# Will this change to a Trainium2 kernel pass its check?

The kernel runs 3 model parts in a row (bitnet, griffin, tinyllama) on the 8 cores of one Trainium2 chip. It is written with Tile and Bass and kept as a source tree under src/, which a build step joins into one file. The check builds it, runs it in the instruction-level simulator with the race detector on, and compares the outputs with a reference. The source before the change passes.

## The change

~~~diff
--- a/src/bitnet/attention.py
+++ b/src/bitnet/attention.py
@@ -45,8 +45,11 @@
         nmx, total, inv = (sm[:, j, 5 * self.c + self.i : 5 * self.c + self.i + 1] for j in range(3))
         nc.vector.reduce_max(nmx, s, axis=self.k.X, negate=True)
         nc.scalar.activation(self.p, s, ACT.Exp, bias=nmx, accum_out=total)
-        nc.vector.reciprocal(inv, total)
-        nc.gpsimd.tensor_scalar_mul(self.p, self.p, inv)
+        self.sums = total, inv
+    def normalize(self):
+        total, inv = self.sums
+        self.k.nc.vector.reciprocal(inv, total)
+        self.k.nc.gpsimd.tensor_scalar_mul(self.p, self.p, inv)
     def turn(self):
         nc, a = self.k.nc, self.k.arena
         ps = a.bank("tp", (OWN, 4, OWN), BF16)
@@ -75,6 +78,8 @@
         if step < len(tiles):
             tiles[step].scores()
             tiles[step].softmax()
+        if 0 <= step - 1 < len(tiles):
+            tiles[step - 1].normalize()
         if 0 <= step - LAG_TURN < len(tiles):
             tiles[step - LAG_TURN].turn()
         if 0 <= step - LAG_MIX:
@@ -82,7 +87,7 @@
             tiles[done].mix()
             if done % 5 == 4:
                 c = done // 5
-                landed.append(k.landing.data(c, 8 * MIX))
+                landed.append(k.landing.data(f"b_mix{c}", 8 * MIX))
                 by_core = landed[c].rearrange("p (r n) -> p r n", r=8)
                 k.exchange.gather((by_core, k.arena[f"b_mix{c}"][:], "R p n -> S p R n"))
     return landed
--- a/src/bitnet/mlp.py
+++ b/src/bitnet/mlp.py
@@ -1,6 +1,6 @@
 from src.bitnet.config import D, EPS, FFC, FFR, KC, MAIN, OWN, REM0, TC
 from src.common.layout import chunks, in_blocks, in_runs, own_columns
-from src.common.mm import ACT, chain, side_by_side
+from src.common.mm import ACT, chain
 from src.common.norms import rstd_from_sums
 from src.common.sums import added, partial
 def load(k):
@@ -11,10 +11,15 @@
         k.stream.load(a["b_wgu"][:, 16:, j, :], in_blocks(w[REM0:, :]), packet=2 * FFC)
 def load_down(k):
     a, w = k.arena, k.ins["bitnet_w_down"]
-    k.nc.gpsimd.memset(a["b_wdr"][:32, :], 0.0)
+    k.nc.gpsimd.memset(a["b_wdr"][:], 0.0)
     for m in range(3):
         k.stream.load(a["b_wd"][:, m, :], w[m * 128 : (m + 1) * 128, :])
     k.stream.load(a["b_wdr"][16:64, :], w[384:FFC, :])
+def pair_up(k):
+    for j in range(2):
+        k.nc.gpsimd.tensor_copy(k.arena["b_wgur"][:, :, j, :], k.arena["b_wgu"][:, :, j, FFC - 64 :])
+    for c in range(2):
+        k.nc.gpsimd.memset(k.arena[f"b_hidr{c}"][64:, :], 0.0)
 def scales(k, c, sums):
     nc, a = k.nc, k.arena
     ps = a.bank("misc", (128, 512))
@@ -34,7 +39,7 @@
     nc.vector.tensor_mul(r3, r3, rs)
 def gated(k, dst, c, turn, gate, up, n):
     nc, a = k.nc, k.arena
-    relu, act = (a["b_gated"][:n, turn % 3, j, :] for j in range(2))
+    relu, act = (a["b_gated"][:n, turn % 2, j, :] for j in range(2))
     nc.scalar.activation(relu, gate, ACT.Relu)
     nc.vector.tensor_mul(act, relu, up)
     nc.vector.tensor_mul(relu, relu, a[f"b_r3{c}"][:n, 1, :])
@@ -46,24 +51,22 @@
     def group(m):
         gate, up = (a.bank("acc", (128, TC)) for _ in range(2))
         for j, ps in enumerate((gate, up)):
-            chain(nc, ps[:], ((w[:, i, j, m * 128 : (m + 1) * 128], rhs[i]) for i in range(KC)))
+            last = chain(nc, ps[:], ((w[:, i, j, m * 128 : (m + 1) * 128], rhs[i]) for i in range(KC)))
         if m == 0:
             scales(k, c, sums)
+            k.stream.hold(last)
         gated(k, a[f"b_hid{c}"][:, m, :], c, m, gate[:], up[:], 128)
     def last():
         ps = a.bank("acc", (128, TC))
-        side_by_side(
-            nc,
-            [ps[64 * j : 64 * j + 64, :] for j in range(2)],
-            [[(w[:, i, j, FFC - 64 : FFC], rhs[i]) for j in range(2)] for i in range(KC)],
-        )
+        pairs = a["b_wgur"][:].rearrange("p i j n -> p i (j n)")
+        chain(nc, ps[:], ((pairs[:, i, :], rhs[i]) for i in range(KC)))
         up = a["b_gated"][64:128, 0, 1, :]
         nc.scalar.copy(up, ps[64:128, :])
         relu, act = a["b_gated"][:64, 0, 0, :], a["b_gated"][:64, 1, 0, :]
         nc.scalar.activation(relu, ps[:64, :], ACT.Relu)
         nc.vector.tensor_mul(act, relu, up)
         nc.vector.tensor_mul(relu, relu, a[f"b_r3{c}"][:64, 1, :])
-        nc.vector.tensor_mul(a[f"b_hidr{c}"][:], act, relu)
+        nc.vector.tensor_mul(a[f"b_hidr{c}"][:64], act, relu)
     return [lambda m=m: group(m) for m in range(3)] + [last]
 def down(k, c):
     a = k.arena
@@ -72,10 +75,10 @@
         return [(w[:, m, cols], hid[:, m, :]) for m in range(3)] + [(wr[:, cols], hidr[:])]
     main = lambda g: terms(slice(g // 2 * MAIN + g % 2, g // 2 * MAIN + MAIN, 2))
     rest = lambda g: terms(slice(REM0 + g * 128, REM0 + (g + 1) * 128))
-    part, partr = a[f"b_part{c}"], a[f"b_partr{c}"]
+    part, partr = a["b_part"], a["b_partr"]
     partial(k, part[:], 16, main)
     partial(k, partr[:], 4, rest)
-    landed = k.landing.data(c, 16 * TC + 8 * OWN)
+    landed = k.landing.data(f"b_sum{c}", 16 * TC + 8 * OWN)
     by_core = lambda ap: ap.rearrange("p (s n) -> p s n", s=8)
     k.exchange.scatter(
         (by_core(landed[:, : 16 * TC]), by_core(part[:]), "R p S n -> S p R n"),
@@ -84,8 +87,8 @@
     return landed
 def finish(k, c, landed):
     nc, a = k.nc, k.arena
-    ps = added(k, landed[:, : 16 * TC], 2)
-    nc.vector.tensor_add(a[f"b_y{c}"][:], ps[:].rearrange("p (m t) -> p m t", m=2), a[f"b_x1{c}"][:])
-    ps = added(k, landed[:, 16 * TC :], 1)
-    nc.vector.tensor_add(a[f"b_yr{c}"][:], ps[:], a[f"b_x1r{c}"][:])
+    rest = added(k, landed[:, 16 * TC :], 1)
+    main = added(k, landed[:, : 16 * TC], 2)
+    nc.vector.tensor_add(a[f"b_y{c}"][:], main[:].rearrange("p (m t) -> p m t", m=2), a[f"b_x1{c}"][:])
+    nc.vector.tensor_add(a[f"b_yr{c}"][:], rest[:], a[f"b_x1r{c}"][:])
 
--- a/src/bitnet/plan.py
+++ b/src/bitnet/plan.py
@@ -34,14 +34,17 @@
         Buf("b_xrr", (128, 2 * OWN), BF16, B_QKV, B_WO),
         Buf("b_wgu", (128, KC, 2, FFC), BF16, B_QKV, B_MLP),
         Buf("b_wd", (128, 3, D), BF16, B_QKV, B_MLP),
-        Buf("b_wdr", (64, D), BF16, B_QKV, B_MLP),
-        Buf("b_gated", (128, 3, 2, TC), F32, B_MLP, B_MLP),
+        Buf("b_wdr", (128, D), BF16, B_QKV, B_MLP),
+        Buf("b_wgur", (128, KC, 2, 64), BF16, B_ATT, B_MLP),
+        Buf("b_gated", (128, 2, 2, TC), F32, B_MLP, B_MLP),
+        Buf("b_part", (128, 8 * 2 * TC), BF16, B_MLP, G_IN),
+        Buf("b_partr", (128, 8 * OWN), BF16, B_MLP, G_IN),
     ]
     for c in "01":
         out += [
             Buf("b_mix" + c, (128, MIX), BF16, B_ATT, B_MLP),
-            Buf("b_x1" + c, (128, 2, TC), F32, B_WO, B_DOWN),
-            Buf("b_x1r" + c, (128, OWN), F32, B_WO, B_DOWN),
+            Buf("b_x1" + c, (128, 2, TC), F32, B_WO, G_IN),
+            Buf("b_x1r" + c, (128, OWN), F32, B_WO, G_IN),
             Buf("b_sq" + c, (128, 2, TC), BF16, B_WO, B_MLP),
             Buf("b_sqr" + c, (128, OWN), BF16, B_WO, B_MLP),
             Buf("b_xg" + c, (128, 2, TC), BF16, B_WO, B_DOWN),
@@ -49,9 +52,7 @@
             Buf("b_st" + c, (1, TC + OWN), F32, B_WO, B_DOWN),
             Buf("b_r3" + c, (128, 2, TC), F32, B_MLP, B_MLP),
             Buf("b_hid" + c, (128, 3, TC), BF16, B_MLP, B_MLP),
-            Buf("b_hidr" + c, (64, TC), BF16, B_MLP, B_MLP),
-            Buf("b_part" + c, (128, 8 * 2 * TC), BF16, B_MLP, G_IN),
-            Buf("b_partr" + c, (128, 8 * OWN), BF16, B_MLP, G_IN),
+            Buf("b_hidr" + c, (128, TC), BF16, B_ATT, B_MLP),
             Buf("b_y" + c, (128, 2, TC), BF16, B_MLP, G_MLP),
             Buf("b_yr" + c, (128, OWN), BF16, B_MLP, G_IN),
             Buf("b_ytok" + c, (OWN, 2, MAIN), BF16, B_DOWN, G_GATE),
--- a/src/bitnet/proj.py
+++ b/src/bitnet/proj.py
@@ -35,7 +35,7 @@
     nc.vector.tensor_scalar_mul(a[f"b_xgr{c}"][:], x1r[:], k.rows.col("b_gmr"))
 def hand_out(k, c):
     nc, a = k.nc, k.arena
-    landed = k.landing.data(c, 16 * TC + 8 * OWN)
+    landed = k.landing.data(f"b_x1{c}", 16 * TC + 8 * OWN)
     k.exchange.gather(
         share(landed[:, : 16 * TC], a[f"b_xg{c}"][:]),
         (landed[:, 16 * TC :].rearrange("p (r t) -> p r t", r=8), a[f"b_xgr{c}"][:], "R p t -> S p R t"),
--- a/src/common/arena.py
+++ b/src/common/arena.py
@@ -44,10 +44,14 @@
         self.bufs = {b.name: b for b in bufs}
         assert len(self.bufs) == len(bufs), "two buffers share a name"
         self.offsets = place(bufs)
-        self.tiles = {}
+        self.tiles, self.stage = {}, 0
+    def enter(self, stage):
+        assert stage > self.stage
+        self.stage = stage
     def __getitem__(self, name):
+        b = self.bufs[name]
+        assert b.first <= self.stage <= b.last, f"{name}: stages {b.first} to {b.last}, used in {self.stage}"
         if name not in self.tiles:
-            b = self.bufs[name]
             self.tiles[name] = self.sbuf.tile(list(b.shape), b.dtype, name=name, offset=self.offsets[name])
         return self.tiles[name]
     def bank(self, tag, shape, dtype=mybir.dt.float32):
--- a/src/common/exchange.py
+++ b/src/common/exchange.py
@@ -3,7 +3,7 @@
 from src.common.cores import CORES, GROUP
 POOL = [mybir.EngineType.Pool]
 SETS = 40
-UNSETTLED = 3
+UNSETTLED = 2
 ENGINES = 8
 PHYSICAL = {(arm.node_id_4, arm.logical): int(arm) % 128 for arm in (ArmIdentity(i, n=512) for i in range(512))}
 class Exchange:
--- a/src/common/landing.py
+++ b/src/common/landing.py
@@ -2,22 +2,23 @@
 from src.common.consts import ALWAYS
 from src.common.cores import BF16, F32
 SLOT = 3200
-SLOTS = 3
 STATS = 240
+SLOTS = {
+    "b_mix0": "a0", "b_x10": "a1", "b_sum0": "a2", "g_x0": "a0", "g_u0": "a1", "g_ts0": "a2", "g_x10": "a0", "g_sum0": "a1",
+    "b_mix1": "b0", "b_x11": "b1", "b_sum1": "b0", "g_x1": "b1", "g_u1": "b0", "g_ts1": "a1", "g_x11": "b0", "g_sum1": "b1",
+    "t_x": "b0", "t_mix": "b1", "t_y": "b0",
+}
 def buffers():
-    out = [Buf(f"l_data{c}{s}", (128, SLOT), BF16, *ALWAYS) for c in range(2) for s in range(SLOTS)]
+    out = [Buf("l_" + s, (128, SLOT), BF16, *ALWAYS) for s in sorted(set(SLOTS.values()))]
     return out + [Buf(f"l_stat{c}{s}", (8, STATS), F32, *ALWAYS) for c in range(2) for s in range(2)]
 class Landing:
     def __init__(self, k):
         self.k, self.turn = k, {}
     def aps(self):
         return [self.k.arena[b.name][:] for b in buffers()]
-    def data(self, c, width):
-        return self._next("data", c, SLOTS)[:, :width]
+    def data(self, name, width):
+        return self.k.arena["l_" + SLOTS[name]][:, :width]
     def stats(self, c, width):
-        return self._next("stat", c, 2)[:, :width]
-    def _next(self, kind, c, slots):
-        turn = self.turn.get((kind, c), -1) + 1
-        self.turn[kind, c] = turn
-        return self.k.arena[f"l_{kind}{c}{turn % slots}"]
+        turn = self.turn[c] = self.turn.get(c, -1) + 1
+        return self.k.arena[f"l_stat{c}{turn % 2}"][:, :width]
 
--- a/src/common/mm.py
+++ b/src/common/mm.py
@@ -4,7 +4,8 @@
 def chain(nc, out, terms):
     terms = list(terms)
     for i, (lhsT, rhs) in enumerate(terms):
-        nc.tensor.matmul(out, lhsT=lhsT, rhs=rhs, start=i == 0, stop=i == len(terms) - 1)
+        last = nc.tensor.matmul(out, lhsT=lhsT, rhs=rhs, start=i == 0, stop=i == len(terms) - 1)
+    return last
 def side_by_side(nc, outs, steps):
     steps = list(steps)
     for i, terms in enumerate(steps):
--- a/src/common/norms.py
+++ b/src/common/norms.py
@@ -1,9 +1,15 @@
-from src.common.mm import ACT, ALU, chain
+from src.common.arena import Buf
+from src.common.consts import ALWAYS
+from src.common.cores import F32
+from src.common.mm import ALU, chain
+from src.common.rsqrt import rsqrt
+def buffers():
+    return [Buf("n_mean", (128, 160), F32, *ALWAYS), Buf("n_step", (128, 160), F32, *ALWAYS)]
 def rstd_from_sums(k, out, sums, width, eps):
-    nc = k.nc
-    nc.vector.tensor_scalar(out, sums, 1.0 / width, eps, op0=ALU.mult, op1=ALU.add)
-    nc.scalar.activation(out, out, ACT.Sqrt)
-    nc.vector.reciprocal(out, out)
+    p, n = out.shape
+    mean, step = (k.arena[b][:p, :n] for b in ("n_mean", "n_step"))
+    k.nc.vector.tensor_scalar(mean, sums, 1.0 / width, eps, op0=ALU.mult, op1=ALU.add)
+    rsqrt(k, out, mean, step)
 def own_sums(k, row, squares):
     nc = k.nc
     ps, at = k.arena.bank("misc", (1, 512)), 0
--- /dev/null
+++ b/src/common/rsqrt.py
@@ -0,0 +1,14 @@
+from concourse import mybir
+from src.common.mm import ALU
+GUESS = 0x5F3759DF
+STEPS = 4
+def rsqrt(k, y, x, t):
+    nc = k.nc
+    bits = lambda ap: ap.bitcast(mybir.dt.int32)
+    nc.vector.tensor_scalar(bits(t), bits(x), 1, None, op0=ALU.logical_shift_right)
+    nc.vector.tensor_scalar(bits(y), bits(t), -1, GUESS, op0=ALU.mult, op1=ALU.add)
+    for _ in range(STEPS):
+        nc.vector.scalar_tensor_tensor(t, y, -0.5, y, op0=ALU.mult, op1=ALU.mult)
+        nc.vector.tensor_mul(t, t, x)
+        nc.vector.scalar_tensor_tensor(y, t, 1.5, y, op0=ALU.add, op1=ALU.mult)
+
--- a/src/common/stream.py
+++ b/src/common/stream.py
@@ -1,9 +1,17 @@
+from concourse import mybir
+SYNC = mybir.DependencyInfo(mybir.DependencyClass.Sync, mybir.DependencyReason.DATA)
 PACKET = 512
 class Stream:
     def __init__(self, k):
-        self.k = k
+        self.k, self.gate = k, None
+    def hold(self, until):
+        self.gate = until
     def load(self, dst, src, packet=PACKET):
-        return self.k.nc.sync.dma_start(out=dst, in_=src, max_dma_last_dim=packet)
+        load = self.k.nc.sync.dma_start(out=dst, in_=src, max_dma_last_dim=packet)
+        if self.gate is not None:
+            self.k.tc.add_manual_dep(load.ins, self.gate.ins.name, SYNC, reason="loads wait for an exchange")
+            self.gate = None
+        return load
     def small(self, dst, src):
         return self.k.nc.gpsimd.dma_start(out=dst, in_=src)
     def store(self, out, tile):
--- a/src/griffin/gates.py
+++ b/src/griffin/gates.py
@@ -25,22 +25,23 @@
             nc.scalar.activation(
                 a[f"g_{name}{c}"][:, m, :], ps[:], ACT.Tanh, bias=h[:, bias + m : bias + m + 1], scale=0.5
             )
-    for m in range(2):
-        recur(k, c, m)
-    ts = k.landing.data(c, 16 * n)
+    recur(k, c)
+    ts = k.landing.data(f"g_ts{c}", 16 * n)
     k.exchange.gather(share(ts, a[f"g_ts{c}"][:]))
     return ts
-def recur(k, c, m):
+def recur(k, c):
     nc, a = k.nc, k.arena
-    keep, feed, root, trail, u = (a[f"g_{x}{c}"][:, m, :] for x in ("tr", "ti", "root", "trail", "uc"))
-    s = a["g_half"][:, m : m + 1]
-    nc.scalar.activation(keep, keep, ACT.Exp, bias=s, scale=s)
-    nc.vector.scalar_tensor_tensor(root, keep, -1.0, keep, op0=ALU.mult, op1=ALU.mult)
-    nc.vector.tensor_scalar(root, root, 0.25, 0.25, op0=ALU.mult, op1=ALU.add)
-    nc.scalar.activation(root, root, ACT.Sqrt)
-    nc.vector.scalar_tensor_tensor(feed, feed, 1.0, u, op0=ALU.add, op1=ALU.mult)
-    nc.vector.tensor_mul(feed, feed, root)
-    first = 0.0 if c == 0 else a[f"g_trail{c - 1}"][:, m, -1:]
-    nc.vector.tensor_tensor_scan(trail, keep, feed, first, op0=ALU.mult, op1=ALU.add)
-    nc.vector.tensor_mul(a[f"g_ts{c}"][:, m, :], trail, a[f"g_side{c}"][:, m, :])
+    keep, feed, root, trail, u = (a[f"g_{x}{c}"] for x in ("tr", "ti", "root", "trail", "uc"))
+    for m in range(2):
+        s = a["g_half"][:, m : m + 1]
+        nc.scalar.activation(keep[:, m, :], keep[:, m, :], ACT.Exp, bias=s, scale=s)
+    nc.vector.scalar_tensor_tensor(root[:], keep[:], -1.0, keep[:], op0=ALU.mult, op1=ALU.mult)
+    nc.vector.tensor_scalar(root[:], root[:], 0.25, 0.25, op0=ALU.mult, op1=ALU.add)
+    nc.scalar.activation(root[:], root[:], ACT.Sqrt)
+    nc.vector.scalar_tensor_tensor(feed[:], feed[:], 1.0, u[:], op0=ALU.add, op1=ALU.mult)
+    nc.vector.tensor_mul(feed[:], feed[:], root[:])
+    for m in range(2):
+        first = 0.0 if c == 0 else a[f"g_trail{c - 1}"][:, m, -1:]
+        nc.vector.tensor_tensor_scan(trail[:, m, :], keep[:, m, :], feed[:, m, :], first, op0=ALU.mult, op1=ALU.add)
+    nc.vector.tensor_mul(a[f"g_ts{c}"][:], trail[:], a[f"g_side{c}"][:])
 
--- a/src/griffin/handover.py
+++ b/src/griffin/handover.py
@@ -7,7 +7,7 @@
     y, xg, sq, st = (a[f"{x}{c}"] for x in ("b_y", "g_xg", "g_sq", "g_st"))
     for m in range(2):
         nc.vector.tensor_scalar_mul(xg[:, m, :], y[:, m, :n], k.rows.col("g_g_a", m))
-    landed = k.landing.data(c, 16 * n)
+    landed = k.landing.data(f"g_x{c}", 16 * n)
     k.exchange.gather(share(landed, xg[:]))
     nc.scalar.activation(sq[:], y[:, :, :n], ACT.Square)
     own_sums(k, st[:], [[sq[:, m, :] for m in range(2)]])
--- a/src/griffin/inputs.py
+++ b/src/griffin/inputs.py
@@ -23,7 +23,7 @@
         u = a["g_u"][:, m, TAPS - 1 + t0 : TAPS - 1 + t0 + n]
         nc.scalar.activation(u, tmp, ACT.Identity, bias=k.rows.col("g_b_u", m))
         convolve(k, c, m)
-    u = k.landing.data(c, 16 * n)
+    u = k.landing.data(f"g_u{c}", 16 * n)
     k.exchange.gather(share(u, a[f"g_ub{c}"][:]))
     return u
 def convolve(k, c, m):
--- a/src/griffin/mlp.py
+++ b/src/griffin/mlp.py
@@ -13,7 +13,7 @@
     nc, a, n = k.nc, k.arena, CHUNKS[c][1]
     w, x, rs = a["g_wgu"], chunks(landed, n), a[f"g_rs2{c}"]
     def group(m):
-        gate, up = (a["g_gated"][:, m % 3, j, :n] for j in range(2))
+        gate, up = (a["g_gated"][:, m % 2, j, :n] for j in range(2))
         for j, dst in enumerate((gate, up)):
             ps = a.bank("acc", (128, n))
             chain(nc, ps[:], ((w[:, i, j, m * 128 : (m + 1) * 128], x[i]) for i in range(KC)))
@@ -30,7 +30,7 @@
         cols = slice(g // 2 * MAIN + g % 2, g // 2 * MAIN + MAIN, 2)
         return [(w[:, m, cols], hid[:, m, :]) for m in range(FFC // 128)]
     partial(k, part[:], 16, terms)
-    landed = k.landing.data(c, 16 * n)
+    landed = k.landing.data(f"g_sum{c}", 16 * n)
     by_core = lambda ap: ap.rearrange("p (s n) -> p s n", s=8)
     k.exchange.scatter((by_core(landed), by_core(part[:]), "R p S n -> S p R n"))
     return landed
--- a/src/griffin/plan.py
+++ b/src/griffin/plan.py
@@ -5,14 +5,16 @@
 VECTORS = ("g_a", "b_y", "b_u", "rate", "b_r", "b_i", "b_o", "g_m")
 def buffers():
     out = [
-        Buf("g_wyu", (128, KC, 2, MAIN), BF16, B_WO, G_GATE),
-        Buf("g_wri", (128, KC, 2, MAIN), BF16, B_WO, G_WO),
-        Buf("g_wo", (128, KC, MAIN), BF16, B_WO, G_MLP),
-        Buf("g_wgu", (128, KC, 2, FFC), BF16, B_DOWN, G_DOWN),
+        Buf("g_wyu", (128, KC, 2, MAIN), BF16, B_MLP, G_GATE),
+        Buf("g_wri", (128, KC, 2, MAIN), BF16, B_MLP, G_WO),
+        Buf("g_wo", (128, KC, MAIN), BF16, B_MLP, G_MLP),
+        Buf("g_wgu", (128, KC, 2, FFC), BF16, B_MLP, G_DOWN),
         Buf("g_wd", (128, FFC // 128, D), BF16, B_DOWN, G_DOWN),
         Buf("g_u", (128, 2, TAPS - 1 + TOKENS), F32, B_DOWN, G_GATE),
-        Buf("g_half", (128, 8), F32, B_DOWN, G_WO),
-        Buf("g_gated", (128, 3, 2, CHUNKS[0][1]), F32, G_MLP, G_DOWN),
+        Buf("g_half", (128, 8), F32, B_WO, G_WO),
+        Buf("g_gated", (128, 2, 2, CHUNKS[0][1]), F32, G_MLP, G_DOWN),
+        Buf("g_part0", (128, 8 * 2 * CHUNKS[0][1]), BF16, G_MLP, T_QKV),
+        Buf("g_part1", (128, 8 * 2 * CHUNKS[1][1]), BF16, G_MLP, T_QKV),
     ]
     for c, (_, n) in enumerate(CHUNKS):
         c = str(c)
@@ -35,7 +37,6 @@
             Buf("g_x1" + c, (128, 2, n), F32, G_WO, G_DOWN),
             Buf("g_x1g" + c, (128, 2, n), BF16, G_WO, G_DOWN),
             Buf("g_hid" + c, (128, FFC // 128, n), BF16, G_MLP, G_DOWN),
-            Buf("g_part" + c, (128, 8 * 2 * n), BF16, G_MLP, T_QKV),
             Buf("g_y" + c, (128, 2, n), BF16, G_DOWN, T_WO),
             Buf("g_ytok" + c, (80, 2, MAIN), BF16, G_DOWN, T_WO),
         ]
--- a/src/griffin/proj.py
+++ b/src/griffin/proj.py
@@ -14,7 +14,7 @@
             x1[:, m, :], ps[:], col("g_b_o", m), a[f"b_y{c}"][:, m, :n], op0=ALU.add, op1=ALU.add
         )
         nc.scalar.activation(x1g[:, m, :], x1[:, m, :], ACT.Copy, scale=col("g_g_m", m))
-    landed = k.landing.data(c, 16 * n)
+    landed = k.landing.data(f"g_x1{c}", 16 * n)
     k.exchange.gather(share(landed, x1g[:]))
     sq, st = a[f"g_sq{c}"], a[f"g_st2{c}"]
     nc.scalar.activation(sq[:], x1[:], ACT.Square)
--- a/src/schedule.py
+++ b/src/schedule.py
@@ -7,7 +7,7 @@
 from src.bitnet import proj as b_proj
 from src.bitnet import qkv as b_qkv
 from src.bitnet import rotary as b_rot
-from src.common import consts, landing
+from src.common import consts, landing, norms, stages
 from src.common.cores import Cores
 from src.common.exchange import Exchange
 from src.common.rows import Rows
@@ -28,7 +28,7 @@
 ENGINE = mybir.EngineType
 ORDERED = {ENGINE.PE, ENGINE.Activation, ENGINE.DVE, ENGINE.Pool, ENGINE.SP}
 def buffers(rows):
-    own = consts.buffers() + rows.buffers() + landing.buffers()
+    own = consts.buffers() + rows.buffers() + landing.buffers() + norms.buffers()
     return own + b_plan.buffers() + g_plan.buffers() + t_plan.buffers()
 def vectors():
     rows = Rows()
@@ -65,43 +65,52 @@
     b_qkv.trade(k, kv)
     b_rot.query_tables(k)
     b_qkv.q(k)
+    k.arena.enter(stages.B_ATT)
     mixes = b_att.attention(k)
+    k.arena.enter(stages.B_WO)
     k.rows.turn(k)
     b_inputs.residual(k)
     return mixes
 def bitnet_mlp(k, mixes):
-    for load in (g_in.load, g_gates.load, g_proj.load, t_cache.load_keys):
-        load(k)
+    b_mlp.pair_up(k)
+    g_gates.constants(k)
     x1, y, out = [], {}, {}
     for c in range(2):
         b_proj.project(k, c, mixes[c])
         x1.append(b_proj.hand_out(k, c))
+    k.arena.enter(stages.B_MLP)
     def down(c):
         y[c] = b_mlp.down(k, c)
     def finish(c):
         b_mlp.finish(k, c, y[c])
         out[c] = g_hand.hand_over(k, c)
-    weave(b_mlp.gate_up(k, 0, *x1[0]), (4, [lambda: down(0)]))
+    def load():
+        for part in (g_in.load, g_gates.load, g_proj.load, g_mlp.load):
+            part(k)
+    weave(b_mlp.gate_up(k, 0, *x1[0]), (1, [load]), (4, [lambda: down(0)]))
     weave(b_mlp.gate_up(k, 1, *x1[1]), (2, [lambda: finish(0)]), (4, [lambda: down(1)]))
+    k.arena.enter(stages.B_DOWN)
     b_out.output(k, 0)
-    g_mlp.load(k)
+    t_cache.load_keys(k)
     g_mlp.load_down(k)
-    g_gates.constants(k)
+    t_cache.load_values(k)
     t_rot.matrices(k)
     t_rot.mask(k)
     return out, lambda: finish(1)
 def griffin(k, x, finish_bitnet):
     u, ts, x1, y = {}, {}, {}, {}
+    k.arena.enter(stages.G_IN)
     u[0] = g_in.u_branch(k, 0, *x[0])
     g_in.side_branch(k, 0, x[0][0])
     finish_bitnet()
     t_cache.turn_keys(k, 0, 32)
     b_out.output(k, 1)
+    k.arena.enter(stages.G_GATE)
     ts[0] = g_gates.gates(k, 0, u[0])
     u[1] = g_in.u_branch(k, 1, *x[1])
     g_in.side_branch(k, 1, x[1][0])
     t_cache.turn_keys(k, 32, 60)
-    t_cache.load_rest(k)
+    k.arena.enter(stages.G_WO)
     t_cache.load_weights(k)
     k.outputs.store(0)
     x1[0] = g_proj.project(k, 0, ts[0])
@@ -112,8 +121,10 @@
         g_mlp.finish(k, c, y[c])
     def down(c):
         y[c] = g_mlp.down(k, c)
+    k.arena.enter(stages.G_MLP)
     weave(g_mlp.gate_up(k, 0, *x1[0]), (2, [project]))
     weave(g_mlp.gate_up(k, 1, *x1[1]), (4, [lambda: down(1), lambda: down(0)]))
+    k.arena.enter(stages.G_DOWN)
     finish(1)
     out = t_qkv.hand_over(k)
     finish(0)
@@ -121,10 +132,14 @@
         g_out.output(k, c)
     return out
 def tinyllama(k, x, sums):
+    k.arena.enter(stages.T_QKV)
     t_qkv.project(k, x, sums)
     t_qkv.turn(k)
+    k.arena.enter(stages.T_ATT)
     banks, new = t_att.scores(k)
     t_att.maxima(k, banks, new)
     t_att.weights(k, banks, new)
-    t_out.output(k, t_att.mix(k))
+    mixes = t_att.mix(k)
+    k.arena.enter(stages.T_WO)
+    t_out.output(k, mixes)
 
--- a/src/tinyllama/attention.py
+++ b/src/tinyllama/attention.py
@@ -99,7 +99,7 @@
     for g in range(2):
         src = lambda ap: ap.rearrange("p n (h g) -> p h n g", g=2)[:, :, :, g]
         nc.vector.tensor_mul(a["t_mix"][64 * g : 64 * g + 64], src(odd[:]), src(rec[:]))
-    landed = k.landing.data(1, 8 * COLS // 2)
+    landed = k.landing.data("t_mix", 8 * COLS // 2)
     k.exchange.gather((landed.rearrange("p (r n) -> p r n", r=8), a["t_mix"][:].rearrange("p h n -> p (h n)"), "R p n -> S p R n"))
     return landed
 
--- a/src/tinyllama/cache.py
+++ b/src/tinyllama/cache.py
@@ -9,10 +9,10 @@
     k.stream.load(a["t_wq"][:], in_runs(k.ins["tinyllama_w_q"], KC))
     for j, name in enumerate(("k", "v")):
         k.stream.load(a["t_wkv"][:, :, 64 * j : 64 * j + 64], in_runs(k.ins["tinyllama_w_" + name], KC))
-def load_rest(k):
+    k.stream.load(a["t_wo"][:], in_blocks(k.ins["tinyllama_w_o"]))
+def load_values(k):
     a = k.arena
     k.stream.load(a["t_vc"][:], k.ins["tinyllama_v_past"].rearrange("n o (p c) e -> p (n o) c e", c=BLOCKS), packet=640)
-    k.stream.load(a["t_wo"][:], in_blocks(k.ins["tinyllama_w_o"]))
 def turn_keys(k, lo, hi):
     nc, a = k.nc, k.arena
     keys = a["t_kc"][:].rearrange("p n c e -> p (n c e)")
--- a/src/tinyllama/output.py
+++ b/src/tinyllama/output.py
@@ -21,7 +21,7 @@
         nc.tensor.transpose(ps[:, m * 128 : (m + 1) * 128], y[:, m, :], a["c_ident"][:])
     for m in range(2):
         nc.scalar.copy(own_columns(tok[:], m), ps[:, m * 128 : (m + 1) * 128])
-    every = k.landing.data(1, 8 * MAIN)[:SEQS]
+    every = k.landing.data("t_y", 8 * MAIN)[:SEQS]
     k.exchange.gather((every.rearrange("p (r f) -> p r f", r=8), tok[:], "R p f -> S p R f"))
     k.stream.store(k.outs[2][:, :], every)
 
--- a/src/tinyllama/plan.py
+++ b/src/tinyllama/plan.py
@@ -1,13 +1,13 @@
 from src.common.arena import Buf
 from src.common.cores import BF16, F32
-from src.common.stages import B_DOWN, B_WO, G_DOWN, G_GATE, G_IN, G_WO, T_ATT, T_QKV, T_WO
+from src.common.stages import B_DOWN, G_DOWN, G_GATE, G_IN, G_WO, T_ATT, T_QKV, T_WO
 from src.tinyllama.config import BLOCKS, COLS, DH, GROUPS, KC, MAIN, OWN, SEQS
 def buffers():
     return [
         Buf("t_wq", (128, KC, GROUPS * DH), BF16, G_WO, T_QKV),
         Buf("t_wkv", (128, KC, 2 * DH), BF16, G_WO, T_QKV),
-        Buf("t_kc", (128, OWN, BLOCKS, DH), BF16, B_WO, G_GATE),
-        Buf("t_vc", (128, OWN, BLOCKS, DH), BF16, G_WO, T_ATT),
+        Buf("t_kc", (128, OWN, BLOCKS, DH), BF16, B_DOWN, G_GATE),
+        Buf("t_vc", (128, OWN, BLOCKS, DH), BF16, B_DOWN, T_ATT),
         Buf("t_kT", (128, OWN * BLOCKS // 2, 128), BF16, G_IN, T_ATT),
         Buf("t_wo", (128, KC, MAIN), BF16, G_WO, T_WO),
         Buf("t_rot", (128, 2, 128), BF16, B_DOWN, T_QKV),
--- a/src/tinyllama/qkv.py
+++ b/src/tinyllama/qkv.py
@@ -11,7 +11,7 @@
     y, sq = a["g_y1"][:, :, at : at + SEQS], a["t_sq"]
     for m in range(2):
         nc.vector.tensor_scalar_mul(a["t_xg"][:, m, :], y[:, m, :], k.rows.col("t_g_a", m))
-    landed = k.landing.data(1, 16 * SEQS)
+    landed = k.landing.data("t_x", 16 * SEQS)
     k.exchange.gather(share(landed, a["t_xg"][:]))
     nc.scalar.activation(sq[:], y, ACT.Square)
     own_sums(k, a["t_st"][:], [[sq[:, m, :] for m in range(2)]])
~~~

## Review

The diff lowers UNSETTLED from 3 to 2 in src/common/exchange.py and assigns the data landing slots by name in src/common/landing.py. Who reads UNSETTLED, and which semaphores and waits does an exchange set?

~~~text
$ cat -n src/common/exchange.py | sed -n '1,80p'
1	from concourse import mybir
2	from concourse.libnrt import ArmIdentity, get_dma_mask_from_physical
3	from src.common.cores import CORES, GROUP
4	POOL = [mybir.EngineType.Pool]
5	SETS = 40
6	UNSETTLED = 3
7	ENGINES = 8
8	PHYSICAL = {(arm.node_id_4, arm.logical): int(arm) % 128 for arm in (ArmIdentity(i, n=512) for i in range(512))}
9	class Exchange:
10	    def __init__(self, k, landings):
11	        self.k, self.landings, self.pending = k, landings, []
12	    def __enter__(self):
13	        self.scope = self.k.tc.collective(replica_groups=GROUP, shared_outs=self.landings, sems=2 * SETS)
14	        self.cc = self.scope.__enter__()
15	        self.free = list(zip(self.cc.sems[::2], self.cc.sems[1::2]))
16	        return self
17	    def __exit__(self, *error):
18	        if error[0] is None:
19	            self._settle(0)
20	        return self.scope.__exit__(*error)
21	    def _settle(self, keep):
22	        while len(self.pending) > keep:
23	            sem, count, sources = self.pending.pop(0)
24	            self.cc.wait_inc(sem, count, acquire_for_writing=sources, block_collective=True)
25	    def _sent(self, read, count, sources):
26	        self.pending.append((read, count, sources))
27	        self._settle(UNSETTLED)
28	    def gather(self, *moves):
29	        self._broadcast(moves, "repeat")
30	    def scatter(self, *moves):
31	        self._broadcast(moves, "rearrange")
32	    def _broadcast(self, moves, kind):
33	        (sem, read), total, sources = self.free.pop(0), 0, []
34	        for dst, src, pattern, *plain in moves:
35	            total += self.cc.remote_dma_broadcast_einops(dst, src, remote_sem=sem, local_sem=read, **{kind: pattern})
36	            sources += plain or [src]
37	        self.cc.wait_inc(sem, total, acquire=[m[0] for m in moves])
38	        self._sent(read, self.k.nc.gpsimd.remote_dma_broadcast_local_sem_inc * len(moves), sources)
39	    def to_sibling(self, *moves):
40	        sem, read = self.free.pop(0)
41	        for arm in self.k.tc.SwitchCoreId(POOL, n=128):
42	            self._send(arm, arm.pa.phys ^ 1, sem, read, moves)
43	        self._sent(read, ENGINES * len(moves), [m[1] for m in moves])
44	        self.cc.wait_inc(sem, ENGINES * len(moves), acquire=[m[0] for m in moves])
45	    def to_first(self, *moves):
46	        sem, read = self.free.pop(0)
47	        for arm in self.k.tc.SwitchCoreId(POOL, n=512):
48	            rank = arm.logical % CORES
49	            first = PHYSICAL[arm.node_id_4, arm.logical - rank]
50	            self._send(arm, first, sem, read, [(dst(rank), src) for dst, src in moves])
51	            if rank == 0:
52	                total = ENGINES * len(moves) * CORES
53	                self.cc.wait_inc(sem, total, acquire=[dst(r) for dst, _ in moves for r in range(CORES)])
54	        self._sent(read, ENGINES * len(moves), [m[1] for m in moves])
55	    def _send(self, arm, target, sem, read, moves):
56	        for dst, src in moves:
57	            self.cc.remote_dma(
58	                dst,
59	                src,
60	                remote_sem=sem,
61	                local_sem=read,
62	                pid=target % CORES,
63	                routing_id=arm.pa.rid,
64	                dma_engine_mask=engines(arm.pa.phys, target),
65	            )
66	def engines(src, dst):
67	    mask = get_dma_mask_from_physical(src, dst)
68	    while mask.bit_count() > ENGINES:
69	        mask &= mask - 1
70	    return mask
~~~

Lines 17 to 54 show that the read semaphore of a send is waited for on its sources once UNSETTLED later sends are pending, or at the exit, while landings get their acquire in the sending call. From the src/schedule.py hunk: which calls lie between the two mlp down calls that now share b_part?

~~~text
$ cat -n src/schedule.py | sed -n '28,107p'
28	ENGINE = mybir.EngineType
29	ORDERED = {ENGINE.PE, ENGINE.Activation, ENGINE.DVE, ENGINE.Pool, ENGINE.SP}
30	def buffers(rows):
31	    own = consts.buffers() + rows.buffers() + landing.buffers()
32	    return own + b_plan.buffers() + g_plan.buffers() + t_plan.buffers()
33	def vectors():
34	    rows = Rows()
35	    for add in (b_plan.rows, g_plan.rows, t_plan.rows):
36	        add(rows)
37	    return rows
38	def run(k):
39	    with k.tc.manual_schedule(engines=ORDERED):
40	        k.rows.load_rows(k, first=True)
41	        b_inputs.load(k)
42	        b_inputs.load_tables(k)
43	        k.cores = Cores(k.nc)
44	        b_qkv.load(k)
45	        b_proj.load(k)
46	        consts.make(k)
47	        with Exchange(k, k.landing.aps() + b_plan.landings(k) + k.outputs.aps()) as k.exchange:
48	            mixes = bitnet_attention(k)
49	            griffin_in = bitnet_mlp(k, mixes)
50	            tinyllama_in = griffin(k, *griffin_in)
51	            tinyllama(k, *tinyllama_in)
52	        k.outputs.store(1)
53	def bitnet_attention(k):
54	    b_inputs.squares(k)
55	    k.rows.turn(k, first=True)
56	    b_inputs.turn(k)
57	    b_att.masks(k)
58	    k.rows.load_rows(k)
59	    b_inputs.load_residual(k)
60	    kv = b_qkv.kv(k)
61	    b_inputs.scale(k)
62	    b_rot.tables(k)
63	    b_mlp.load(k)
64	    b_mlp.load_down(k)
65	    b_qkv.trade(k, kv)
66	    b_rot.query_tables(k)
67	    b_qkv.q(k)
68	    mixes = b_att.attention(k)
69	    k.rows.turn(k)
70	    b_inputs.residual(k)
71	    return mixes
72	def bitnet_mlp(k, mixes):
73	    for load in (g_in.load, g_gates.load, g_proj.load, t_cache.load_keys):
74	        load(k)
75	    x1, y, out = [], {}, {}
76	    for c in range(2):
77	        b_proj.project(k, c, mixes[c])
78	        x1.append(b_proj.hand_out(k, c))
79	    def down(c):
80	        y[c] = b_mlp.down(k, c)
81	    def finish(c):
82	        b_mlp.finish(k, c, y[c])
83	        out[c] = g_hand.hand_over(k, c)
84	    weave(b_mlp.gate_up(k, 0, *x1[0]), (4, [lambda: down(0)]))
85	    weave(b_mlp.gate_up(k, 1, *x1[1]), (2, [lambda: finish(0)]), (4, [lambda: down(1)]))
86	    b_out.output(k, 0)
87	    g_mlp.load(k)
88	    g_mlp.load_down(k)
89	    g_gates.constants(k)
90	    t_rot.matrices(k)
91	    t_rot.mask(k)
92	    return out, lambda: finish(1)
93	def griffin(k, x, finish_bitnet):
94	    u, ts, x1, y = {}, {}, {}, {}
95	    u[0] = g_in.u_branch(k, 0, *x[0])
96	    g_in.side_branch(k, 0, x[0][0])
97	    finish_bitnet()
98	    t_cache.turn_keys(k, 0, 32)
99	    b_out.output(k, 1)
100	    ts[0] = g_gates.gates(k, 0, u[0])
101	    u[1] = g_in.u_branch(k, 1, *x[1])
102	    g_in.side_branch(k, 1, x[1][0])
103	    t_cache.turn_keys(k, 32, 60)
104	    t_cache.load_rest(k)
105	    t_cache.load_weights(k)
106	    k.outputs.store(0)
107	    x1[0] = g_proj.project(k, 0, ts[0])
~~~

The exchange file shows gather, scatter, to_sibling and to_first as the sending calls. From those names and from the tiles and slots of the diff: which lines of src/ send, which take a landing slot, and which call rstd_from_sums, added, partial or own_sums?

~~~text
$ grep -rnE 'exchange\.|landing\.|rstd_from_sums\(|added\(|partial\(|own_sums\(' src
src/griffin/gates.py:30:    ts = k.landing.data(c, 16 * n)
src/griffin/gates.py:31:    k.exchange.gather(share(ts, a[f"g_ts{c}"][:]))
src/griffin/proj.py:17:    landed = k.landing.data(c, 16 * n)
src/griffin/proj.py:18:    k.exchange.gather(share(landed, x1g[:]))
src/griffin/proj.py:21:    own_sums(k, st[:], [[sq[:, m, :] for m in range(2)]])
src/griffin/handover.py:10:    landed = k.landing.data(c, 16 * n)
src/griffin/handover.py:11:    k.exchange.gather(share(landed, xg[:]))
src/griffin/handover.py:13:    own_sums(k, st[:], [[sq[:, m, :] for m in range(2)]])
src/griffin/output.py:6:    k.exchange.to_first(*k.outputs.moves(1, tok, t0))
src/griffin/inputs.py:26:    u = k.landing.data(c, 16 * n)
src/griffin/inputs.py:27:    k.exchange.gather(share(u, a[f"g_ub{c}"][:]))
src/griffin/mlp.py:32:    partial(k, part[:], 16, terms)
src/griffin/mlp.py:33:    landed = k.landing.data(c, 16 * n)
src/griffin/mlp.py:35:    k.exchange.scatter((by_core(landed), by_core(part[:]), "R p S n -> S p R n"))
src/griffin/mlp.py:39:    ps = added(k, landed, 2)
src/schedule.py:31:    own = consts.buffers() + rows.buffers() + landing.buffers()
src/schedule.py:47:        with Exchange(k, k.landing.aps() + b_plan.landings(k) + k.outputs.aps()) as k.exchange:
src/common/sums.py:4:def partial(k, dst, groups, terms):
src/common/sums.py:18:def added(k, landed, groups):
src/common/norms.py:2:def rstd_from_sums(k, out, sums, width, eps):
src/common/norms.py:7:def own_sums(k, row, squares):
src/common/norms.py:16:    rows = k.landing.stats(c, row.shape[-1])
src/common/norms.py:17:    k.exchange.gather((rows, row, "R p n -> S (R p) n"))
src/common/norms.py:23:    rstd_from_sums(k, out, ps[:, :n], width, eps)
src/tinyllama/output.py:24:    every = k.landing.data(1, 8 * MAIN)[:SEQS]
src/tinyllama/output.py:25:    k.exchange.gather((every.rearrange("p (r f) -> p r f", r=8), tok[:], "R p f -> S p R f"))
src/tinyllama/attention.py:102:    landed = k.landing.data(1, 8 * COLS // 2)
src/tinyllama/attention.py:103:    k.exchange.gather((landed.rearrange("p (r n) -> p r n", r=8), a["t_mix"][:].rearrange("p h n -> p (h n)"), "R p n -> S p R n"))
src/tinyllama/qkv.py:14:    landed = k.landing.data(1, 16 * SEQS)
src/tinyllama/qkv.py:15:    k.exchange.gather(share(landed, a["t_xg"][:]))
src/tinyllama/qkv.py:17:    own_sums(k, a["t_st"][:], [[sq[:, m, :] for m in range(2)]])
src/bitnet/proj.py:38:    landed = k.landing.data(c, 16 * TC + 8 * OWN)
src/bitnet/proj.py:39:    k.exchange.gather(
src/bitnet/proj.py:46:    own_sums(k, st[:], [[sq[:, m, :] for m in range(2)], [sqr[:]]])
src/bitnet/output.py:14:    k.exchange.to_first(*k.outputs.moves(0, tok, t0), (rest, rtok[:, 0, :]))
src/bitnet/inputs.py:50:    rstd_from_sums(k, rs[:, :3], ss[:, :3], D, EPS)
src/bitnet/mlp.py:32:    rstd_from_sums(k, rs, ps[:, :TC], D, EPS)
src/bitnet/mlp.py:76:    partial(k, part[:], 16, main)
src/bitnet/mlp.py:77:    partial(k, partr[:], 4, rest)
src/bitnet/mlp.py:78:    landed = k.landing.data(c, 16 * TC + 8 * OWN)
(46 lines in all)
~~~

The list names norms.py:16-17 as one more landing with a gather, and schedule.py:84-85 name down(0), finish(0) and down(1) around b_part; the list does not show who calls the norms.py gather. From added: which banks does src/common/sums.py take?

~~~text
$ grep -rnE 'bank|BANK|PSUM|psum|space=|bufs=|ALWAYS|^def |^[A-Z_, ]+ = ' src/common
src/common/sums.py:3:BANK = 512
src/common/sums.py:4:def partial(k, dst, groups, terms):
src/common/sums.py:7:    per = BANK // n
src/common/sums.py:10:        ps = k.arena.bank("acc", (128, per * n))
src/common/sums.py:18:def added(k, landed, groups):
src/common/sums.py:22:    ps = k.arena.bank("acc", (128, width))
src/common/mm.py:2:ACT = mybir.ActivationFunctionType
src/common/mm.py:3:ALU = mybir.AluOpType
src/common/mm.py:4:def chain(nc, out, terms):
src/common/mm.py:8:def side_by_side(nc, outs, steps):
src/common/mm.py:13:def evacuate(k, dst, ps):
src/common/stages.py:1:B_QKV, B_ATT, B_WO, B_MLP, B_DOWN, G_IN, G_GATE, G_WO, G_MLP, G_DOWN, T_QKV, T_ATT, T_WO = range(13)
src/common/landing.py:2:from src.common.consts import ALWAYS
src/common/landing.py:4:SLOT = 3200
src/common/landing.py:5:SLOTS = 3
src/common/landing.py:6:STATS = 240
src/common/landing.py:7:def buffers():
src/common/landing.py:8:    out = [Buf(f"l_data{c}{s}", (128, SLOT), BF16, *ALWAYS) for c in range(2) for s in range(SLOTS)]
src/common/landing.py:9:    return out + [Buf(f"l_stat{c}{s}", (8, STATS), F32, *ALWAYS) for c in range(2) for s in range(2)]
src/common/cores.py:2:CORES = 8
src/common/cores.py:3:PAIRS = 4
src/common/cores.py:4:GROUP = [list(range(CORES))]
src/common/outputs.py:13:        ps = a.bank("tp", (tile, tiles, 256), BF16)
src/common/arena.py:3:SBUF_BYTES = 203 * 1024
src/common/arena.py:4:ALIGN = 32
src/common/arena.py:5:SIZE = {mybir.dt.bfloat16: 2, mybir.dt.float32: 4, mybir.dt.int32: 4}
src/common/arena.py:19:ORDERS = (
src/common/arena.py:24:def place(bufs, limit=SBUF_BYTES):
src/common/arena.py:29:def _place(bufs, order):
src/common/arena.py:42:    def __init__(self, sbuf, psum, bufs):
src/common/arena.py:43:        self.sbuf, self.psum = sbuf, psum
src/common/arena.py:53:    def bank(self, tag, shape, dtype=mybir.dt.float32):
src/common/arena.py:54:        return self.psum[tag].tile(list(shape), dtype, name=f"ps_{tag}", tag=tag)
src/common/stream.py:1:PACKET = 512
src/common/rows.py:3:from src.common.consts import ALWAYS
src/common/rows.py:17:            Buf("cols128", (128, 1, 32), F32, *ALWAYS),
src/common/rows.py:18:            Buf("cols256", (128, 2, 32), F32, *ALWAYS),
src/common/rows.py:39:        ps = a.bank("tp", (128, 2, 32), BF16)
src/common/weave.py:1:def weave(steps, *others):
src/common/consts.py:4:MASKED = -32768.0
(64 lines in all)
~~~

The earlier list of sends shows own_sums in norms.py and its callers. From own_sums and rstd_from_sums in the diff: does own_sums send by itself, or does another function with the gather at line 17 have to be called?

~~~text
$ cat -n src/common/norms.py | sed -n '1,30p'
1	from src.common.mm import ACT, ALU, chain
2	def rstd_from_sums(k, out, sums, width, eps):
3	    nc = k.nc
4	    nc.vector.tensor_scalar(out, sums, 1.0 / width, eps, op0=ALU.mult, op1=ALU.add)
5	    nc.scalar.activation(out, out, ACT.Sqrt)
6	    nc.vector.reciprocal(out, out)
7	def own_sums(k, row, squares):
8	    nc = k.nc
9	    ps, at = k.arena.bank("misc", (1, 512)), 0
10	    for group in squares:
11	        m = group[0].shape[-1]
12	        chain(nc, ps[:, at : at + m], [(k.arena["c_ones"][:, 0:1], sq) for sq in group])
13	        at += m
14	    nc.vector.tensor_copy(row, ps[:, :at])
15	def share_sums(k, c, row):
16	    rows = k.landing.stats(c, row.shape[-1])
17	    k.exchange.gather((rows, row, "R p n -> S (R p) n"))
18	    return rows
19	def rstd_of_rows(k, out, rows, width, eps):
20	    ps = k.arena.bank("misc", (128, 512))
21	    n = rows.shape[-1]
22	    k.nc.tensor.matmul(ps[:, :n], lhsT=k.arena["c_ones8"][:], rhs=rows, start=True, stop=True)
23	    rstd_from_sums(k, out, ps[:, :n], width, eps)
~~~

From added and partial in the src/bitnet/mlp.py hunk: through which call does partial write the b_part tile, and from which bank tag does added take the two banks that finish now holds together?

~~~text
$ cat -n src/common/sums.py | sed -n '1,40p'
1	from concourse import mybir
2	from src.common.mm import evacuate
3	BANK = 512
4	def partial(k, dst, groups, terms):
5	    nc = k.nc
6	    n = dst.shape[-1] // groups
7	    per = BANK // n
8	    for g0 in range(0, groups, per):
9	        count = min(per, groups - g0)
10	        ps = k.arena.bank("acc", (128, per * n))
11	        for g in range(count):
12	            pairs = terms(g0 + g)
13	            for i, (lhsT, rhs) in enumerate(pairs):
14	                nc.tensor.matmul(
15	                    ps[:, g * n : (g + 1) * n], lhsT=lhsT, rhs=rhs, start=i == 0, stop=i == len(pairs) - 1
16	                )
17	        evacuate(k, dst[:, g0 * n : (g0 + count) * n], ps[:, : count * n])
18	def added(k, landed, groups):
19	    nc = k.nc
20	    width = landed.shape[-1] // 8
21	    n = width // groups
22	    ps = k.arena.bank("acc", (128, width))
23	    for g in range(groups):
24	        for r in range(8):
25	            at = r * width + g * n
26	            nc.tensor.matmul(
27	                ps[:, g * n : (g + 1) * n],
28	                lhsT=k.arena["c_ident"][:],
29	                rhs=landed[:, at : at + n],
30	                start=r == 0,
31	                stop=r == 7,
32	            )
33	    return ps
~~~

From Arena in the diff, which gains enter and a stage assertion: how does place lay out buffers, and when does it refuse?

~~~text
$ cat -n src/common/arena.py | sed -n '1,75p'
1	from dataclasses import dataclass
2	from concourse import mybir
3	SBUF_BYTES = 203 * 1024
4	ALIGN = 32
5	SIZE = {mybir.dt.bfloat16: 2, mybir.dt.float32: 4, mybir.dt.int32: 4}
6	@dataclass(frozen=True)
7	class Buf:
8	    name: str
9	    shape: tuple
10	    dtype: object
11	    first: int
12	    last: int
13	    @property
14	    def bytes(self):
15	        n = SIZE[self.dtype]
16	        for s in self.shape[1:]:
17	            n *= s
18	        return -(-n // ALIGN) * ALIGN
19	ORDERS = (
20	    lambda b: (-b.bytes, b.first, b.name),
21	    lambda b: (-b.bytes * (b.last - b.first + 1), b.name),
22	    lambda b: (-min(b.last - b.first, 8), -b.bytes, b.name),
23	)
24	def place(bufs, limit=SBUF_BYTES):
25	    plans = [_place(bufs, order) for order in ORDERS]
26	    end, offsets = min(plans, key=lambda p: p[0])
27	    assert end <= limit, f"SBUF plan: ends at {end} bytes, limit {limit}"
28	    return offsets
29	def _place(bufs, order):
30	    done, offsets = [], {}
31	    for b in sorted(bufs, key=order):
32	        taken = sorted((o, o + c.bytes) for c, o in done if c.first <= b.last and b.first <= c.last)
33	        at = 0
34	        for lo, hi in taken:
35	            if at + b.bytes <= lo:
36	                break
37	            at = max(at, hi)
38	        done.append((b, at))
39	        offsets[b.name] = at
40	    return max(o + b.bytes for b, o in done), offsets
41	class Arena:
42	    def __init__(self, sbuf, psum, bufs):
43	        self.sbuf, self.psum = sbuf, psum
44	        self.bufs = {b.name: b for b in bufs}
45	        assert len(self.bufs) == len(bufs), "two buffers share a name"
46	        self.offsets = place(bufs)
47	        self.tiles = {}
48	    def __getitem__(self, name):
49	        if name not in self.tiles:
50	            b = self.bufs[name]
51	            self.tiles[name] = self.sbuf.tile(list(b.shape), b.dtype, name=name, offset=self.offsets[name])
52	        return self.tiles[name]
53	    def bank(self, tag, shape, dtype=mybir.dt.float32):
54	        return self.psum[tag].tile(list(shape), dtype, name=f"ps_{tag}", tag=tag)
~~~

A share_sums call is what sends the statistics, own_sums sends nothing; partial writes its dst through evacuate, and added takes the acc tag. The callers of share_sums were not in those lines. From share_sums and Exchange line 47 of src/schedule.py: who calls share_sums, how are the landings fetched at stage 0, what are the chunk sizes, and how many acc banks exist?

~~~text
$ grep -rnE 'share_sums\(|def aps|def landings|return \[.*arena|^CHUNKS|^TC|^FFC|^OWN|^TOKENS|tile_pool|"acc":|acc=|for .*\("acc"|"o_|def weave|Outputs\(' src
src/main.py:12:BANKS = {"acc": 5, "tp": 2, "misc": 1}
src/main.py:33:        k.rows.k, k.stream, k.landing, k.outputs = k, Stream(k), Landing(k), Outputs(k, 2)
src/griffin/proj.py:22:    return landed, share_sums(k, c, st[:])
src/griffin/handover.py:14:    return landed, share_sums(k, c, st[:])
src/griffin/config.py:5:TOKENS = 256
src/griffin/config.py:6:CHUNKS = ((0, 160), (160, 96))
src/griffin/config.py:8:FFC = FF // 8
src/common/landing.py:13:    def aps(self):
src/common/landing.py:14:        return [self.k.arena[b.name][:] for b in buffers()]
src/common/outputs.py:8:    def aps(self):
src/common/weave.py:1:def weave(steps, *others):
src/common/norms.py:15:def share_sums(k, c, row):
src/tinyllama/config.py:5:OWN = SEQS // 2
src/tinyllama/qkv.py:18:    return landed, share_sums(k, 1, a["t_st"][:])
src/bitnet/proj.py:47:    return landed, share_sums(k, c, st[:])
src/bitnet/config.py:6:TOKENS = 320
src/bitnet/config.py:7:CHUNKS = ((0, 160), (160, 160))
src/bitnet/config.py:8:TC = 160
src/bitnet/config.py:9:OWN = 80
src/bitnet/config.py:16:FFC = FF // 8
src/bitnet/plan.py:66:def landings(k):
src/bitnet/plan.py:67:    return [k.arena[n][:] for n in ("b_kT", "b_v")]
~~~

The arena lines show that place lets two buffers share bytes if their stage ranges are disjoint; the new assertion in the diff compares first and last with the stage entered. From the src/bitnet/plan.py hunk: which stages hold the b_ tiles, above all the trade landings opened at stage B_QKV?

~~~text
$ cat -n src/bitnet/plan.py | sed -n '1,80p'
1	from concourse import bass
2	from src.bitnet.config import D, DH, FFC, KC, MAIN, MIX, OWN, TC, TILES, TOKENS
3	from src.common.arena import Buf
4	from src.common.cores import BF16, F32
5	from src.common.stages import B_ATT, B_DOWN, B_MLP, B_QKV, B_WO, G_GATE, G_IN, G_MLP
6	def buffers():
7	    out = [
8	        Buf("b_xtok", (128, 3, D), BF16, B_QKV, B_QKV),
9	        Buf("b_junk", (128, D), BF16, B_QKV, B_QKV),
10	        Buf("b_xT", (128, KC, TOKENS), BF16, B_QKV, B_QKV),
11	        Buf("b_ss", (128, 2, 4), F32, B_QKV, B_QKV),
12	        Buf("b_diag", (128, 3, 2, 128), BF16, B_QKV, B_QKV),
13	        Buf("b_rb", (128, TOKENS), F32, B_QKV, B_QKV),
14	        Buf("b_cs", (128, 3, 4, 64), BF16, B_QKV, B_QKV),
15	        Buf("b_cosT", (128, 3, TOKENS), F32, B_QKV, B_QKV),
16	        Buf("b_sinT", (128, 3, TOKENS), F32, B_QKV, B_QKV),
17	        Buf("b_turn", (128, 2, 2, TOKENS), BF16, B_QKV, B_QKV),
18	        Buf("b_wkv", (128, KC, 2, DH), BF16, B_QKV, B_QKV),
19	        Buf("b_wq", (128, KC, 3 * DH), BF16, B_QKV, B_QKV),
20	        Buf("b_vT", (128, TOKENS), BF16, B_QKV, B_QKV),
21	        Buf("b_kT", (128, 2, TOKENS), BF16, B_QKV, B_WO),
22	        Buf("b_v", (OWN, 2, TILES * DH), BF16, B_QKV, B_WO),
23	        Buf("b_qT", (128, 2, TOKENS), BF16, B_QKV, B_ATT),
24	        Buf("b_qsT", (128, TC), BF16, B_QKV, B_ATT),
25	        Buf("b_mask", (OWN, 3, OWN), BF16, B_QKV, B_ATT),
26	        Buf("b_p", (OWN, 4, TOKENS), BF16, B_ATT, B_ATT),
27	        Buf("b_pT", (OWN, 3, 4, OWN), BF16, B_ATT, B_ATT),
28	        Buf("b_sm", (OWN, 3, 10), F32, B_ATT, B_ATT),
29	        Buf("b_wom", (128, KC, MAIN), BF16, B_QKV, B_WO),
30	        Buf("b_wor", (128, KC, 128), BF16, B_QKV, B_WO),
31	        Buf("b_xrtok", (128, 3, MAIN), BF16, B_QKV, B_WO),
32	        Buf("b_xrrtok", (OWN, 2, 128), BF16, B_QKV, B_WO),
33	        Buf("b_xr", (128, 2, TOKENS), BF16, B_QKV, B_WO),
34	        Buf("b_xrr", (128, 2 * OWN), BF16, B_QKV, B_WO),
35	        Buf("b_wgu", (128, KC, 2, FFC), BF16, B_QKV, B_MLP),
36	        Buf("b_wd", (128, 3, D), BF16, B_QKV, B_MLP),
37	        Buf("b_wdr", (64, D), BF16, B_QKV, B_MLP),
38	        Buf("b_gated", (128, 3, 2, TC), F32, B_MLP, B_MLP),
39	    ]
40	    for c in "01":
41	        out += [
42	            Buf("b_mix" + c, (128, MIX), BF16, B_ATT, B_MLP),
43	            Buf("b_x1" + c, (128, 2, TC), F32, B_WO, B_DOWN),
44	            Buf("b_x1r" + c, (128, OWN), F32, B_WO, B_DOWN),
45	            Buf("b_sq" + c, (128, 2, TC), BF16, B_WO, B_MLP),
46	            Buf("b_sqr" + c, (128, OWN), BF16, B_WO, B_MLP),
47	            Buf("b_xg" + c, (128, 2, TC), BF16, B_WO, B_DOWN),
48	            Buf("b_xgr" + c, (128, OWN), BF16, B_WO, B_DOWN),
49	            Buf("b_st" + c, (1, TC + OWN), F32, B_WO, B_DOWN),
50	            Buf("b_r3" + c, (128, 2, TC), F32, B_MLP, B_MLP),
51	            Buf("b_hid" + c, (128, 3, TC), BF16, B_MLP, B_MLP),
52	            Buf("b_hidr" + c, (64, TC), BF16, B_MLP, B_MLP),
53	            Buf("b_part" + c, (128, 8 * 2 * TC), BF16, B_MLP, G_IN),
54	            Buf("b_partr" + c, (128, 8 * OWN), BF16, B_MLP, G_IN),
55	            Buf("b_y" + c, (128, 2, TC), BF16, B_MLP, G_MLP),
56	            Buf("b_yr" + c, (128, OWN), BF16, B_MLP, G_IN),
57	            Buf("b_ytok" + c, (OWN, 2, MAIN), BF16, B_DOWN, G_GATE),
58	            Buf("b_yrtok" + c, (OWN, 1, 128), BF16, B_DOWN, G_GATE),
59	        ]
60	    return out
61	def rows(r):
62	    r.add("b_ga", 128, KC, lambda k: k.ins["bitnet_g_a"].rearrange("(i q) -> i q", q=128))
63	    gm = lambda k, q: k.ins["bitnet_g_m"].rearrange("(i q) -> i q", q=q)
64	    r.add("b_gm", 256, 1, lambda k: gm(k, 256)[bass.ds(k.cores.rank, 1), :])
65	    r.add("b_gmr", 128, 1, lambda k: gm(k, 128)[bass.ds(k.cores.pair + 16, 1), :])
66	def landings(k):
67	    return [k.arena[n][:] for n in ("b_kT", "b_v")]
~~~

From the src/griffin/plan.py hunk: what sizes and stage ranges have the g_ tiles that now lie beside the bitnet weights from B_MLP on?

~~~text
$ grep -rnE 'Buf\(|^[A-Z][A-Z0-9, ]* = |^def load|memset' src/griffin
src/griffin/gates.py:4:def load(k):
src/griffin/proj.py:5:def load(k):
src/griffin/config.py:2:D = 2048
src/griffin/config.py:3:KC = D // 128
src/griffin/config.py:4:MAIN = D // 8
src/griffin/config.py:5:TOKENS = 256
src/griffin/config.py:6:CHUNKS = ((0, 160), (160, 96))
src/griffin/config.py:7:FF = 4096
src/griffin/config.py:8:FFC = FF // 8
src/griffin/config.py:9:TAPS = 4
src/griffin/config.py:10:EPS = 1e-06
src/griffin/inputs.py:5:def load(k):
src/griffin/inputs.py:19:        nc.gpsimd.memset(a["g_u"][:, :, : TAPS - 1], 0.0)
src/griffin/mlp.py:6:def load(k):
src/griffin/mlp.py:9:def load_down(k):
src/griffin/plan.py:5:VECTORS = ("g_a", "b_y", "b_u", "rate", "b_r", "b_i", "b_o", "g_m")
src/griffin/plan.py:8:        Buf("g_wyu", (128, KC, 2, MAIN), BF16, B_WO, G_GATE),
src/griffin/plan.py:9:        Buf("g_wri", (128, KC, 2, MAIN), BF16, B_WO, G_WO),
src/griffin/plan.py:10:        Buf("g_wo", (128, KC, MAIN), BF16, B_WO, G_MLP),
src/griffin/plan.py:11:        Buf("g_wgu", (128, KC, 2, FFC), BF16, B_DOWN, G_DOWN),
src/griffin/plan.py:12:        Buf("g_wd", (128, FFC // 128, D), BF16, B_DOWN, G_DOWN),
src/griffin/plan.py:13:        Buf("g_u", (128, 2, TAPS - 1 + TOKENS), F32, B_DOWN, G_GATE),
src/griffin/plan.py:14:        Buf("g_half", (128, 8), F32, B_DOWN, G_WO),
src/griffin/plan.py:15:        Buf("g_gated", (128, 3, 2, CHUNKS[0][1]), F32, G_MLP, G_DOWN),
src/griffin/plan.py:20:            Buf("g_xg" + c, (128, 2, n), BF16, B_MLP, G_GATE),
src/griffin/plan.py:21:            Buf("g_sq" + c, (128, 2, n), BF16, B_MLP, G_MLP),
src/griffin/plan.py:22:            Buf("g_st" + c, (1, n), F32, B_MLP, G_GATE),
src/griffin/plan.py:23:            Buf("g_st2" + c, (1, n), F32, G_WO, G_DOWN),
src/griffin/plan.py:24:            Buf("g_rs" + c, (128, n), F32, G_IN, G_GATE),
src/griffin/plan.py:25:            Buf("g_rs2" + c, (128, n), F32, G_MLP, G_DOWN),
src/griffin/plan.py:26:            Buf("g_tmp" + c, (128, 2, 2, n), F32, G_IN, G_GATE),
src/griffin/plan.py:27:            Buf("g_side" + c, (128, 2, n), BF16, G_IN, G_WO),
src/griffin/plan.py:28:            Buf("g_uc" + c, (128, 2, n), F32, G_IN, G_WO),
src/griffin/plan.py:29:            Buf("g_ub" + c, (128, 2, n), BF16, G_IN, G_WO),
src/griffin/plan.py:30:            Buf("g_tr" + c, (128, 2, n), F32, G_GATE, G_WO),
src/griffin/plan.py:31:            Buf("g_ti" + c, (128, 2, n), F32, G_GATE, G_WO),
src/griffin/plan.py:32:            Buf("g_root" + c, (128, 2, n), F32, G_GATE, G_WO),
src/griffin/plan.py:33:            Buf("g_trail" + c, (128, 2, n), F32, G_GATE, G_WO),
src/griffin/plan.py:34:            Buf("g_ts" + c, (128, 2, n), BF16, G_GATE, G_MLP),
src/griffin/plan.py:35:            Buf("g_x1" + c, (128, 2, n), F32, G_WO, G_DOWN),
(45 lines in all)
~~~

Those lines give griffin FFC 512 and KC 16; g_half starts at B_WO only after the change. From the first diff hunk: do the b_p slots, the sm columns and LAG_TURN keep the scaling in normalize ahead of the transposes and of the slot's next exponent?

~~~text
$ cat -n src/bitnet/attention.py | sed -n '1,80p'
1	import numpy as np
2	from concourse import bass
3	from src.bitnet.config import DH, MIX, OWN, TC
4	from src.common.consts import MASKED
5	from src.common.cores import BF16
6	from src.common.mm import ACT, ALU
7	TILES_OF_CHUNK = ((0, 0), (0, 1), (2, 0), (1, 0), (1, 1))
8	LAG_TURN, LAG_MIX = 2, 3
9	def masks(k):
10	    nc, m = k.nc, k.arena["b_mask"]
11	    nc.gpsimd.memset(m[:, 0, :], 0.0)
12	    nc.gpsimd.affine_select(
13	        m[:, 0, :], m[:, 0, :], pattern=[[-1, OWN]], compare_op=ALU.is_ge, fill=MASKED, base=0, channel_multiplier=1
14	    )
15	    tri = np.where(np.tril(np.ones((OWN, OWN))) > 0, 0.0, MASKED)
16	    table = np.stack([np.stack([tri, np.full_like(tri, MASKED)], 1), np.stack([0 * tri, tri], 1)])
17	    table = nc.inline_tensor(table.astype(np.float32), name="shared_head_masks")
18	    nc.gpsimd.dma_start(m[:, 1:3, :], table.ap()[bass.ds(k.cores.half, 1)].rearrange("o t b s -> (o t) b s"))
19	def slot(k, head):
20	    pair, half = k.cores.pair, k.cores.half
21	    local = pair + 2 if head == 2 else pair + half * 3 + head
22	    return (local // 4 + half) % 2
23	class Tile:
24	    def __init__(self, k, c, i):
25	        self.k, self.c, self.i = k, c, i
26	        self.head, self.tile = TILES_OF_CHUNK[i]
27	        self.shared = self.head == 2
28	        self.blocks = 2 * c + (2 if self.shared else self.tile + 1)
29	        self.n = self.blocks * OWN
30	        self.p = k.arena["b_p"][:, (5 * c + i) % 4, : self.n]
31	    def scores(self):
32	        k, a, nc = self.k, self.k.arena, self.k.nc
33	        at = self.c * OWN if self.shared else self.c * TC + self.tile * OWN
34	        q = a["b_qsT"][:, at : at + OWN] if self.shared else a["b_qT"][:, self.head, at : at + OWN]
35	        keys = a["b_kT"][:, bass.ds(slot(k, self.head), 1), : self.n]
36	        self.ps = a.bank("acc", (OWN, 4 * OWN))
37	        nc.tensor.matmul(self.ps[:, : self.n], lhsT=q, rhs=keys.rearrange("p o t -> p (o t)"), start=True, stop=False)
38	        masked = a["b_mask"][:, 1:3, :] if self.shared else a["b_mask"][:, 0:1, :]
39	        m = masked.shape[1] * OWN
40	        nc.tensor.matmul(
41	            self.ps[:, self.n - m : self.n], lhsT=a["c_ident"][:OWN, :OWN], rhs=masked, start=False, stop=True
42	        )
43	    def softmax(self):
44	        nc, sm, s = self.k.nc, self.k.arena["b_sm"], self.ps[:, : self.n]
45	        nmx, total, inv = (sm[:, j, 5 * self.c + self.i : 5 * self.c + self.i + 1] for j in range(3))
46	        nc.vector.reduce_max(nmx, s, axis=self.k.X, negate=True)
47	        nc.scalar.activation(self.p, s, ACT.Exp, bias=nmx, accum_out=total)
48	        nc.vector.reciprocal(inv, total)
49	        nc.gpsimd.tensor_scalar_mul(self.p, self.p, inv)
50	    def turn(self):
51	        nc, a = self.k.nc, self.k.arena
52	        ps = a.bank("tp", (OWN, 4, OWN), BF16)
53	        for b in range(self.blocks):
54	            nc.tensor.transpose(ps[:, b, :], self.p[:, b * OWN : (b + 1) * OWN], a["c_ident"][:OWN, :OWN])
55	        self.pT = a["b_pT"][:, (5 * self.c + self.i) % 3, : self.blocks, :]
56	        nc.vector.tensor_copy(self.pT, ps[:, : self.blocks, :])
57	    def mix(self):
58	        k, a, nc = self.k, self.k.arena, self.k.nc
59	        out = a.bank("acc", (128, OWN))
60	        v = a["b_v"][:].rearrange("t s (q e) -> t s q e", e=DH)[:, bass.ds(slot(k, self.head), 1)]
61	        for b in range(self.blocks):
62	            nc.tensor.matmul(
63	                out[:],
64	                lhsT=v[:, :, b, :].rearrange("t o e -> t (o e)"),
65	                rhs=self.pT[:, b, :],
66	                start=b == 0,
67	                stop=b == self.blocks - 1,
68	            )
69	        at = 2 * TC if self.shared else self.head * TC + self.tile * OWN
70	        nc.scalar.copy(a[f"b_mix{self.c}"][:, at : at + OWN], out[:])
71	def attention(k):
72	    landed = []
73	    tiles = [Tile(k, c, i) for c in range(2) for i in range(5)]
74	    for step in range(len(tiles) + LAG_MIX):
75	        if step < len(tiles):
76	            tiles[step].scores()
77	            tiles[step].softmax()
78	        if 0 <= step - LAG_TURN < len(tiles):
79	            tiles[step - LAG_TURN].turn()
80	        if 0 <= step - LAG_MIX:
~~~

The same plan lines leave open which tiles are touched by the loads and constants that schedule.py now calls at other stages. From the arena assertion: which tiles do the griffin files outside the plan use, and at which lines?

~~~text
$ grep -rnE 'a\[f?"|^def |arena\[' src/griffin
src/griffin/gates.py:4:def load(k):
src/griffin/gates.py:6:        k.stream.load(k.arena["g_wri"][:, :, j, :], in_runs(k.ins["griffin_w_" + name], KC))
src/griffin/gates.py:7:def constants(k):
src/griffin/gates.py:9:    h = a["g_half"]
src/griffin/gates.py:18:def gates(k, c, u):
src/griffin/gates.py:20:    w, h, x = a["g_wri"], a["g_half"], chunks(u, n)
src/griffin/gates.py:26:                a[f"g_{name}{c}"][:, m, :], ps[:], ACT.Tanh, bias=h[:, bias + m : bias + m + 1], scale=0.5
src/griffin/gates.py:31:    k.exchange.gather(share(ts, a[f"g_ts{c}"][:]))
src/griffin/gates.py:33:def recur(k, c, m):
src/griffin/gates.py:35:    keep, feed, root, trail, u = (a[f"g_{x}{c}"][:, m, :] for x in ("tr", "ti", "root", "trail", "uc"))
src/griffin/gates.py:36:    s = a["g_half"][:, m : m + 1]
src/griffin/gates.py:43:    first = 0.0 if c == 0 else a[f"g_trail{c - 1}"][:, m, -1:]
src/griffin/gates.py:45:    nc.vector.tensor_mul(a[f"g_ts{c}"][:, m, :], trail, a[f"g_side{c}"][:, m, :])
src/griffin/proj.py:5:def load(k):
src/griffin/proj.py:6:    k.stream.load(k.arena["g_wo"][:], in_runs(k.ins["griffin_w_o"], KC))
src/griffin/proj.py:7:def project(k, c, ts):
src/griffin/proj.py:9:    x, x1, x1g, col = chunks(ts, n), a[f"g_x1{c}"], a[f"g_x1g{c}"], k.rows.col
src/griffin/proj.py:12:        chain(nc, ps[:], ((own_columns(a["g_wo"][:, i, :], m), x[i]) for i in range(KC)))
src/griffin/proj.py:14:            x1[:, m, :], ps[:], col("g_b_o", m), a[f"b_y{c}"][:, m, :n], op0=ALU.add, op1=ALU.add
src/griffin/proj.py:19:    sq, st = a[f"g_sq{c}"], a[f"g_st2{c}"]
src/griffin/handover.py:5:def hand_over(k, c):
src/griffin/handover.py:7:    y, xg, sq, st = (a[f"{x}{c}"] for x in ("b_y", "g_xg", "g_sq", "g_st"))
src/griffin/output.py:2:def output(k, c):
src/griffin/output.py:4:    tok = k.arena[f"g_ytok{c}"][: n // 2]
src/griffin/output.py:5:    k.outputs.turn(tok, k.arena[f"g_y{c}"][:], n // 2)
src/griffin/inputs.py:5:def load(k):
src/griffin/inputs.py:7:        k.stream.load(k.arena["g_wyu"][:, :, j, :], in_runs(k.ins["griffin_w_" + name], KC))
src/griffin/inputs.py:8:def branch(k, c, j, m, landed):
src/griffin/inputs.py:10:    w, x = a["g_wyu"], chunks(landed, n)
src/griffin/inputs.py:13:    tmp = a[f"g_tmp{c}"][:, j, m, :]
src/griffin/inputs.py:14:    nc.vector.tensor_mul(tmp, ps[:], a[f"g_rs{c}"][:])
src/griffin/inputs.py:16:def u_branch(k, c, landed, sums):
src/griffin/inputs.py:19:        nc.gpsimd.memset(a["g_u"][:, :, : TAPS - 1], 0.0)
src/griffin/inputs.py:20:    rstd_of_rows(k, a[f"g_rs{c}"][:], sums, D, EPS)
src/griffin/inputs.py:23:        u = a["g_u"][:, m, TAPS - 1 + t0 : TAPS - 1 + t0 + n]
src/griffin/inputs.py:27:    k.exchange.gather(share(u, a[f"g_ub{c}"][:]))
src/griffin/inputs.py:29:def convolve(k, c, m):
src/griffin/inputs.py:31:    u, out = a["g_u"], a[f"g_uc{c}"][:, m, :]
src/griffin/inputs.py:38:    nc.scalar.copy(a[f"g_ub{c}"][:, m, :], out)
src/griffin/inputs.py:39:def side_branch(k, c, landed):
(55 lines in all)
~~~

The attention lines answer the order question: b_p has 4 slots, sm columns are distinct per tile and LAG_TURN is 2, so normalize at lag 1 comes before turn. The printed griffin lines match the loads of gates, proj and inputs and the constants to their ranges. Open remain the exact SBUF placement, the body of weave, the integer arithmetic of rsqrt, add_manual_dep and the tinyllama tile ranges. Does the check accept the changed kernel?

## Verdict

1. The change shares b_part and b_partr between chunks, fixes landing slots by name, asserts stages, delays normalize and gates loads.
2. b_part: two tiles kept the chunks apart before. Now down(0) appends its sources at exchange.py:26; finish(0) adds a gather (handover.py:11) and the statistics gather (handover.py:14, norms.py:17). The third pending send exceeds UNSETTLED 2, so lines 22-24 acquire b_part for writing before down(1) calls partial (schedule.py:85). With 3 that wait would be missing.
3. Slots: b_sum1 over b_mix1 follows b_x11 from every core. g_u1 over b_sum1 needs g_x1 from every core; added now runs for the rest before main on PE (sums.py:23-32), so g_x1 follows both reads. g_ts1 over g_u0 needs g_u1, whose PE work follows gates(0) (schedule.py:100-101). g_sum0 over g_ts1 follows gate_up(1), which needs g_x11.
4. finish holds two acc banks of 5 (main.py:12): no cycle.
5. normalize at lag 1 precedes turn at lag 2 (attention.py:8); b_p has 4 slots (line 30).
6. The padded b_hidr and b_wdr rows are zeroed in the diff. Stage ranges read for bitnet and griffin cover the listed uses.
7. Open: SBUF fit at B_MLP under arena.py:27, weave's order, rsqrt's integer steps, add_manual_dep, tinyllama ranges. Each is likely sound; the b_part reuse weighs most and is closed.

Forecast: passes.

## The check

~~~text
tile_stack_bitnet_griffin_tinyllama.py: 41 modules, 1631 lines
Relative error of output 0 in the simulator: 5.390e-03
Relative error of output 1 in the simulator: 6.940e-03
Relative error of output 2 in the simulator: 7.001e-03
1 passed
~~~

## What the pass rests on

The kernel passed, with relative errors of at most 7.001e-03. The review closed b_part reuse through UNSETTLED 2 in src/common/exchange.py. From acquire_for_writing at line 24 there: where does lib/ define that wait and name the local semaphore?

~~~text
$ grep -rnE 'acquire_for_writing|def wait_inc|local_sem' lib/concourse
(library or docs, not printed)
~~~

The grep pointed to lib/concourse/open_sends.py, line 2, about sends that count on local_sem=, and its line 654 has a message about an unawaited count; tile.py did not show among the lines printed. From open_sends.py:2: which reuse of a sent buffer does this pass look at?

~~~text
$ cat -n lib/concourse/open_sends.py | sed -n '1,60p'
(library or docs, not printed)
~~~

The same grep names lib/concourse/race_detector.pyi:102 with a local semaphore id. From that parameter: for what does the race detector's stub name a local semaphore id?

~~~text
$ grep -rnE 'remote|local_sem|class |read' lib/concourse/race_detector.pyi
(library or docs, not printed)
~~~

The lines show that open_sends.py judges resets of descriptor rings, a different matter from overwriting a sent tile, and that the race detector's stub names a local semaphore id for a tracked remote-DMA group. Whether Tile adds a wait of its own on b_part is not shown. What does the check report when UNSETTLED is 3 again on the changed kernel?

UNSETTLED 2 makes the statistics gather of finish(0) wait for the local semaphore of the sum0 scatter, with b_part and b_partr acquired for writing. With 3, that scatter is still pending when down(1) writes the shared b_part; its wait then comes only after the sum1 scatter. Arrivals of the peers' sums, read in finish(0), do not prove that this core's own send has been read out. The evacuation of partial then overwrites bytes that the send still reads.

~~~diff
--- a/src/common/exchange.py
+++ b/src/common/exchange.py
@@ -3,7 +3,7 @@
 from src.common.cores import CORES, GROUP
 POOL = [mybir.EngineType.Pool]
 SETS = 40
-UNSETTLED = 2
+UNSETTLED = 3
 ENGINES = 8
 PHYSICAL = {(arm.node_id_4, arm.logical): int(arm) % 128 for arm in (ArmIdentity(i, n=512) for i in range(512))}
 class Exchange:
~~~

Likely a data race: the race detector should raise RaceCondition in the simulated run, naming the b_part tile, written by the evacuation in partial of down(1) while the remote send of the sum0 scatter reads it.

~~~text
tile_stack_bitnet_griffin_tinyllama.py: 41 modules, 1631 lines
E   concourse.bass_interp.WorkerRaceCondition: Worker process crashed during simulation: 2 (exit code 1), 3 (exit code 1), 4 (exit code 1), 5 (exit code 1), 6 (exit code 1), 7 (exit code 1), 8 (exit code 1)
E   Worker 2 raised bass_rust.RaceCondition: Single-core race (core 1)
E   WRITE(b_part_1335) without proper synchronization with prior op READ(b_part_1335) that updates collective_15_88 to 16, but this WRITE only waited on collective_15_88 >= 0. The prior op reads the source of core 1's remote-DMA group 11: 7 of 8 directions arrived; core 1 semaphore 115: arrival value 2, this WRITE is ordered after 32; core 3 semaphore 115: arrival value 6, this WRITE is ordered after 0; core 5 semaphore 115: arrival value 8, this WRITE is ordered after 0; core 4 semaphore 115: arrival value 8, this WRITE is ordered after 0; core 6 semaphore 115: arrival value 8, this WRITE is ordered after 0; core 7 semaphore 115: arrival value 8, this WRITE is ordered after 0; core 2 semaphore 115: arrival value 8, this WRITE is ordered after 0 (semaphore values counted in increments since the start of the program).
E   Prior Instruction I-1433 :  PL RemoteDMABroadcastHostgenTriggerAnt wait:S[Activation_88]>=47 out=[dt.bfloat16@l_a2_153_set:[[3200, 128], [1, 2560]]] in=[dt.bfloat16@b_part_1335_set:[[2560, 128], [1, 2560]]] contiguous_bytes=640 remote_sem=115 remote_sem_name=collective_14_88 local_sem_update=SyncUpdate(sync_type='semaphore', id=116, ant_name='collective_15_88', update_mode='sem-add-imm', update_value=16, update_reg=None) src_stride_d=640 src_stride_i=262144 src_stride_j=0 dst_stride_s=640 dst_stride_i=262144 dst_stride_j=0 dim_i=128 dim_j=1 dst_shared=False cce=0 cce_dtype=0 replica_group_size=8 port_peer_only=False  layer=timed_kernel
E   Current Instruction I-1683 : DVE TensorCopy wait:S[PE_88]>=790 out=[dt.bfloat16@b_part_1335_set:[[2560, 128], [1, 480]]] in=[dt.float32@ps_acc_1670_set:[[480, 128], [1, 480]]]  update:S[DVE_88]++1 layer=timed_kernel
E   Prior READ AP: PhysicalAccessPattern(ap=[[2560, 128], [1, 320]], offset=0, dtype=dt.bfloat16, dynamic_ap_info=None, memref='b_part_1335', memsetref='b_part_1335_set', shape_register=None, bass_ap=None)
E   Current WRITE AP: PhysicalAccessPattern(ap=[[2560, 128], [1, 480]], offset=0, dtype=dt.bfloat16, dynamic_ap_info=None, memref='b_part_1335', memsetref='b_part_1335_set', shape_register=None, bass_ap=None)
E   Shadow view of prior READ:261
E   Shadow view of current WRITE:1038
E   Prior Instruction Traceback:
E     File "test_sim_stack_bitnet_griffin_tinyllama.py", line 1161, in test_tile_stack_bitnet_griffin_tinyllama
E       _rtest()
E     File "test_sim_stack_bitnet_griffin_tinyllama.py", line 867, in test_tile_stack_bitnet_griffin_tinyllama
E       _ret = tile_stack_bitnet_griffin_tinyllama_kernel(tc, ins, outs)
E     File "src/main.py:34, in tile_stack_bitnet_griffin_tinyllama_kernel
E       schedule__run(k)
E     File "src/schedule.py:49, in schedule__run
E       griffin_in = schedule__bitnet_mlp(k, mixes)
E     File "src/schedule.py:90, in schedule__bitnet_mlp
E       common_weave__weave(bitnet_mlp__gate_up(k, 0, *x1[0]), (1, [load]), (4, [lambda: down(0)]))
E     File "src/common/weave.py:11, in common_weave__weave
E       one()
E     File "src/schedule.py:90, in <lambda>
E       common_weave__weave(bitnet_mlp__gate_up(k, 0, *x1[0]), (1, [load]), (4, [lambda: down(0)]))
E     File "src/schedule.py:83, in down
E       y[c] = bitnet_mlp__down(k, c)
E     File "src/bitnet/mlp.py:83, in bitnet_mlp__down
E       k.exchange.scatter(
E     File "src/common/exchange.py:31, in scatter
E       self._broadcast(moves, "rearrange")
E     File "src/common/exchange.py:35, in _broadcast
E       total += self.cc.remote_dma_broadcast_einops(dst, src, remote_sem=sem, local_sem=read, **{kind: pattern})
E     File "concourse/tile.py", line 989, in remote_dma_broadcast_einops
E     File "concourse/bass.py", line 830, in remote_dma_broadcast_einops
E   Current Instruction Traceback:
E     File "test_sim_stack_bitnet_griffin_tinyllama.py", line 1161, in test_tile_stack_bitnet_griffin_tinyllama
E       _rtest()
E     File "test_sim_stack_bitnet_griffin_tinyllama.py", line 867, in test_tile_stack_bitnet_griffin_tinyllama
...
E     File "src/common/mm.py:19, in common_mm__evacuate
E       k.nc.vector.tensor_copy(dst, ps)
E   caused by RuntimeError: in instruction I-1683: OpDebugInfo(OpDebugInfoData { op_name: None, tensorizer_id: None, filename: Some("tile_stack_bitnet_griffin_tinyllama.py"), lineno: Some(425), bass_funcname: Some("common_mm__evacuate"), kernel_name: Some("test_tile_stack_bitnet_griffin_tinyllama:timed_kernel"), 
E   (The other workers' errors are in this exception's `raised`, and on stderr.)
1 failed
~~~

## Why

With UNSETTLED at 2 in src/common/exchange.py, the statistics gather of finish(0) makes _settle wait on the local semaphore of the down(0) scatter, acquiring b_part and b_partr for writing, before down(1) refills them. The changed kernel passed. With only UNSETTLED set back to 3, worker 2 raised RaceCondition: the DVE copy from evacuate wrote b_part, ordered only after collective_15_88 >= 0, which the send reading b_part raises by 16. These runs do not isolate the new landing slots, the order inside finish, normalize, the gated loads or the SBUF placement.

In these runs, one b_part for both chunks held with the first scatter's local wait ahead of the second fill and raced with that wait behind it; the source before the change, with UNSETTLED 3, gave each chunk its own tile.

Read before the verdict: src/common/exchange.py:1-80, src/schedule.py:28-107, src/common/norms.py:1-30, src/common/sums.py:1-40, src/common/arena.py:1-75, src/bitnet/plan.py:1-80, src/bitnet/attention.py:1-80.
